# Will this change to a Trainium2 kernel pass its check?

The kernel runs 3 model parts in a row (nomic, lumina, bloom560) on the 8 cores of one Trainium2 chip. It is written with Tile and Bass and kept as a source tree under src/, which a build step joins into one file. The check builds it, runs it in the instruction-level simulator with the race detector on, and compares the outputs with a reference. The source before the change passes.

## The change

~~~diff
--- a/src/bloom/first.py
+++ b/src/bloom/first.py
@@ -5,7 +5,7 @@
 from src.lumina.mod import mod
 def gate_up(k):
     nc, pe, act, dve = k.nc, k.pe, k.act, k.dve
-    x = k.at("l_h2")[:, 0, :].rearrange("p (b j) -> p b j", b=LKB)
+    x = k.at("l_h2_0")[:, 0, :].rearrange("p (b j) -> p b j", b=LKB)
     ps = [k.bank(i)[:, 0:64].rearrange("p (f t) -> p f t", f=FB) for i in range(2)]
     pe.wait(k.free[0], k.free[1])
     for out, w in zip(ps, (k.t["l_gate"], k.t["l_up"])):
--- a/src/common/exchange.py
+++ b/src/common/exchange.py
@@ -1,10 +1,15 @@
 from contextlib import ExitStack
-ALL = [list(range(8))]
-GATHER, ROWS, SCATTER = ("R p c -> S p R c", "repeat"), ("R p c -> S (R p) c", "repeat"), ("R p s f -> s p R f", "rearrange")
+from concourse.libnrt import PhysicalAddress, get_dma_mask_from_physical, logical_to_physical_core_id
+from concourse.mybir import EngineType
+CORES = 8
+ALL = [list(range(CORES))]
+GATHER, SCATTER = ("R p c -> S p R c", "repeat"), ("R p s f -> s p R f", "rearrange")
+FIRST = ("to core 0", None)
 GROUPS = (
-    {"mod": ("l_mod", GATHER), "n_mix": ("n_recv", SCATTER), "z": ("l_zs", GATHER), "y0": ("y0_rows", ROWS)},
-    {"l_mix": ("l_recv", SCATTER), "x16": ("b_x16s", GATHER), "h2": ("l_h2", GATHER), "b_part0": ("b_px", GATHER), "b_mix": ("b_every", GATHER)},
-    {"b_parts": ("b_parts", GATHER), **{f"rs{c}": (f"l_sum{c}", SCATTER) for c in range(3)}, **{f"y1_{c}": (f"y1_rows{c}", ROWS) for c in range(3)}},
+    {"mod": ("l_mod", GATHER), "n_mix": ("n_recv", SCATTER), "z": ("l_zs", GATHER), "y0": ("y0_rows", FIRST)},
+    {"l_mix": ("l_recv", SCATTER), "x16": ("b_x16s", GATHER), **{f"h2_{q}": (f"l_h2_{q}", GATHER) for q in range(4)},
+     "b_part0": ("b_px", GATHER), "b_mix": ("b_every", GATHER)},
+    {"b_parts": ("b_parts", GATHER), **{f"rs{c}": (f"l_sum{c}", SCATTER) for c in range(3)}, **{f"y1_{c}": (f"y1_rows{c}", FIRST) for c in range(3)}},
 )
 class Exchange:
     def __init__(self, k, dram):
@@ -17,9 +22,31 @@
         self.cc = self.stack.enter_context(self.k.tc.collective(replica_groups=ALL, shared_outs=list(self.outs.values()), sems=len(self.outs)))
     def send(self, name, src):
         pattern, form = self.transfers[name][1]
-        out, sem = self.outs[name], self.cc.sems[list(self.transfers).index(name)]
+        out, sem = self._out_and_sem(name)
         inc = self.cc.remote_dma_broadcast_einops(out, src, remote_sem=sem, **{form: pattern})
         self.cc.wait_inc(sem, inc, acquire=[out])
+    def send_to_first(self, name, src):
+        out, sem = self._out_and_sem(name)
+        n = src.shape[0]
+        for arm in self.k.tc.SwitchCoreId([EngineType.Pool]):
+            rank = arm.logical % CORES
+            if rank == 0:
+                self.cc.wait_inc(sem, sum(_mask(arm, r).bit_count() for r in range(1, CORES)), acquire=[out])
+            else:
+                to = _address(arm, 0)
+                self.cc.remote_dma(out[n * rank : n * rank + n, :], src, remote_sem=sem, pid=to.pnc, routing_id=to.rid, dma_engine_mask=_mask(arm, rank))
+    def _out_and_sem(self, name):
+        return self.outs[name], self.cc.sems[list(self.transfers).index(name)]
     def close(self):
         self.stack.close()
+def _physical(arm, rank):
+    return logical_to_physical_core_id(arm.logical - arm.logical % CORES + rank, int(arm) // 128)
+def _address(arm, rank):
+    return PhysicalAddress.from_phys(_physical(arm, rank))
+def _mask(arm, rank):
+    return get_dma_mask_from_physical(_physical(arm, rank), _physical(arm, 0))
+def on_first(k, engine):
+    for arm in k.tc.SwitchCoreId([engine]):
+        if arm.logical % CORES == 0:
+            yield
 
--- a/src/common/plan.py
+++ b/src/common/plan.py
@@ -20,8 +20,8 @@
     second = lumina.work(heads["qT"].at, end(heads))
     low = bloom.persist(end(second))
     third = bloom.work(end(low))
-    h = pack(ring[f"ring{KEPT.stop}"].at, ("l_recv", (128, 8, 192), BF), ("l_h2", (128, 8, 1536), BF))
-    parts = pack(h["l_h2"].at, *((f"l_sum{c}", (128, 8, 512), BF) for c in range(3)))
+    h = pack(ring[f"ring{KEPT.stop}"].at, ("l_recv", (128, 8, 192), BF), *((f"l_h2_{q}", (128, 8, 384), BF) for q in range(4)))
+    parts = pack(h["l_h2_0"].at, *((f"l_sum{c}", (128, 8, 512), BF) for c in range(3)))
     assert end(first) <= ring["ring0"].at and end(third) <= ring[f"ring{KEPT.start}"].at and end(parts) <= SLAB
     out = [const, kept, recv1, recv2, heads, first, second, low, third, ring, h, parts]
     assert sum(map(len, out)) == len(set().union(*out)), "two buffers of one name"
--- a/src/lumina/ffn.py
+++ b/src/lumina/ffn.py
@@ -6,24 +6,24 @@
     k.t["l_units"] = units
     k.t["l_gate"], k.t["l_up"] = (lambda b, f, n=n: units[n][b // 4][:, b % 4, f * 128 : f * 128 + 128] for n in ("gate", "up"))
     k.t["l_down"] = lambda b, o: units["down"][o // 4][:, b, o % 4 * 128 : o % 4 * 128 + 128]
-def tokens(k, b, a):
-    return k.at("l_h2")[:].rearrange("p r (b j) -> p r b j", b=KB)[:, 4 * a : 4 * a + 4, b, :]
 def hidden(k, steps, side):
     nc, pe, act, dve = k.nc, k.pe, k.act, k.dve
-    for f, a in steps:
-        i = a
+    for q, f in steps:
+        i = f % 2
         banks, done = (4 + i, 6 + i), []
+        x = k.at(f"l_h2_{q}")[:].rearrange("p r (b j) -> p b r j", b=KB)
         for bank, w in zip(banks, (k.t["l_gate"], k.t["l_up"])):
+            ps = k.bank(bank)[:, 0:256]
             pe.wait(k.free[bank])
             for b in range(KB):
-                inst = nc.tensor.matmul(k.bank(bank), w(b, f), tokens(k, b, a), start=b == 0, stop=b == KB - 1)
+                inst = nc.tensor.matmul(ps, w(b, f), x[:, b], start=b == 0, stop=b == KB - 1)
             done.append(pe.tick(inst))
             if bank == banks[0]:
-                t = act.do([done[0], k.t.get(f"l_tanh{i}")], nc.scalar.activation, k.at(f"l_tanh{i}")[:], k.bank(bank), TANH, scale=0.5)
-                s = k.free[bank] = k.t[f"l_tanh{i}"] = dve.do([t], nc.vector.scalar_tensor_tensor, k.at(f"l_silu{i}")[:], k.at(f"l_tanh{i}")[:], 1.0, k.bank(bank), ADD, MUL)
+                t = act.do([done[0], k.t.get(f"l_tanh{i}")], nc.scalar.activation, k.at(f"l_tanh{i}")[:], ps, TANH, scale=0.5)
+                s = k.free[bank] = k.t[f"l_tanh{i}"] = dve.do([t], nc.vector.scalar_tensor_tensor, k.at(f"l_silu{i}")[:], k.at(f"l_tanh{i}")[:], 1.0, ps, ADD, MUL)
             next(side, None)
-        cols = slice(512 * a, 512 * a + 512)
-        k.free[banks[1]] = k.t["l_hid"] = dve.do([s, done[1]], nc.vector.scalar_tensor_tensor, k.at("l_hid")[:, f, cols], k.at(f"l_silu{i}")[:], 0.5, k.bank(banks[1]), MUL, MUL)
+        cols = slice(256 * q, 256 * q + 256)
+        k.free[banks[1]] = k.t["l_hid"] = dve.do([s, done[1]], nc.vector.scalar_tensor_tensor, k.at("l_hid")[:, f, cols], k.at(f"l_silu{i}")[:], 0.5, ps, MUL, MUL)
 def down(k, c, side):
     nc, pe, act, dve = k.nc, k.pe, k.act, k.dve
     part = k.at(f"l_part{c % 2}")
@@ -36,8 +36,8 @@
                 inst = nc.tensor.matmul(k.bank(bank), k.t["l_down"](b, 4 * c + i), k.at("l_hid")[:, b, 512 * a : 512 * a + 512], start=b == 0, stop=b == FB - 1)
             done = pe.tick(inst)
             lane, copy = (act, nc.scalar.copy) if a else (dve, nc.vector.tensor_copy)
-            dst = part[:, 4 * a : 4 * a + 4, i, :]
-            k.free[bank] = lane.do([done], copy, dst, k.bank(bank).rearrange("p (r j) -> p r j", r=4))
+            dst = part[:, :, i, 64 * a : 64 * a + 64].rearrange("p r (q j) -> p q r j", q=2)
+            k.free[bank] = lane.do([done], copy, dst, k.bank(bank).rearrange("p (q r j) -> p q r j", q=2, r=8))
             next(side, None)
     k.stream.release(k.t["l_units"]["down"][c], done)
 def rows(k, c):
--- a/src/lumina/oproj.py
+++ b/src/lumina/oproj.py
@@ -4,6 +4,8 @@
 from src.common.norm import Norm
 from src.lumina.config import EPS, KB, OWN
 from src.lumina.mod import mod
+def quarters(ap):
+    return ap.rearrange("p (q j) -> p q j", q=4)
 def transpose_mix(k):
     nc, pe = k.nc, k.pe
     flat = k.at("l_recv")[:].rearrange("p r e -> p (r e)")
@@ -22,7 +24,8 @@
     nc, pe, act, dve = k.nc, k.pe, k.act, k.dve
     keys(k, range(8), 2)
     transpose_mix(k)
-    x, xT, xb, mT = k.at("l_res"), k.at("l_xT"), k.at("l_xb"), k.at("l_mT")
+    x, xT, mT = k.at("l_res"), k.at("l_xT"), k.at("l_mT")
+    xb = k.at("l_xb")[:].rearrange("p q b j -> p b q j")
     w, gate = Weights(k, "l_o", 3, 4, 512), mod(k, 2)
     norm = Norm(k, x, k.at("l_c"), k.at("l_sq"), k.at("l_ln")[:], k.at("l_r")[:], KB, OWN, 3, EPS, (6, 7))
     pe.wait(*k.t["l_mT"].values())
@@ -35,10 +38,10 @@
         if o % 4 == 3:
             w.release(done)
         if o:
-            norm.add(o - 1, xb[:, o - 1, :], cast)
+            norm.add(o - 1, xb[:, o - 1], cast)
         ready = k.free[b] = dve.do([done], nc.vector.scalar_tensor_tensor, x[:, o, :], k.bank(b)[:, 0:OWN], gate[:, o : o + 1], xT[:, o % 6, :], MUL, ADD)
-        cast = act.do([ready], nc.scalar.copy, xb[:, o, :], x[:, o, :])
-    norm.add(KB - 1, xb[:, KB - 1, :], cast)
+        cast = act.do([ready], nc.scalar.copy, xb[:, o], quarters(x[:, o, :]))
+    norm.add(KB - 1, xb[:, KB - 1], cast)
     norm.center(ready)
     k.act.do([], nc.scalar.copy, k.at("b_x16")[:], x[:, 0:8, 0:16])
     dve.wait(norm.rstd())
@@ -48,5 +51,5 @@
     for b in range(KB):
         scaled = dve.tick(nc.vector.scalar_tensor_tensor(c[:, b, :], c[:, b, :], scale[:, b : b + 1], norm.r, MUL, MUL))
         act.wait(scaled)
-        k.t["l_xb"][b] = act.tick(nc.scalar.activation(xb[:, b, :], c[:, b, :], IDENT, bias=shift[:, b : b + 1]))
+        k.t["l_xb"][b] = act.tick(nc.scalar.activation(xb[:, b], quarters(c[:, b, :]), IDENT, bias=shift[:, b : b + 1]))
 
--- a/src/lumina/plan.py
+++ b/src/lumina/plan.py
@@ -19,10 +19,10 @@
     )
     attn = pack(at, ("l_pT0", (128, KT, 512), BF), ("l_pT1", (128, KT, 512), BF), ("b_keys", (128, 16, 2, 4, 64), BF))
     tail = pack(
-        heads, ("l_res", (128, KB, OWN), F32), ("l_xb", (128, KB, OWN), BF), ("l_c", (128, KB, OWN), F32),
-        *((f"l_{n}{i}", (128, 512), F32) for i in range(2) for n in ("tanh", "silu")), ("l_hid", (128, 4, 1024), BF),
+        heads, ("l_res", (128, KB, OWN), F32), ("l_xb", (128, 4, KB, 32), BF), ("l_c", (128, KB, OWN), F32),
+        *((f"l_{n}{i}", (128, 256), F32) for i in range(2) for n in ("tanh", "silu")), ("l_hid", (128, 4, 1024), BF),
     )
-    over = pack(tail["l_tanh0"].at, ("l_mT", (128, KB, OWN), BF), ("l_sq", (128, KB, OWN), BF))
+    over = pack(tail["l_hid"].at, ("l_mT", (128, KB, OWN), BF), ("l_sq", (128, KB, OWN), BF))
     assert tail["l_hid"].end <= attn["b_keys"].at and tail["l_res"].end <= at
     down = pack(attn["b_keys"].at, *((f"l_part{i}", (128, 8, 4, 128), BF) for i in range(2)))
     last = pack(tail["l_c"].at, ("l_yT", (128, KB, OWN), BF), *((f"l_rows{c}", (128, 512), BF) for c in range(CHUNKS)))
--- a/src/nomic/inputs.py
+++ b/src/nomic/inputs.py
@@ -24,9 +24,9 @@
         k.t["n_own"] = sem.tick(nc.sync.dma_start(own[64:80, i, :], x[bass.ds(pid * 16 + 128 * i, 16), :]))
 def load_tables(k):
     nc, sem = k.nc, Load(k.tc, "n_tab")
-    h = nc.scalar.partition_id() // 4
+    h = nc.gpsimd.partition_id() // 4
     cos, sin = k.at("n_cos"), k.at("n_sin")
     for i, hh in enumerate((h, 1 - h)):
-        load_rows(nc.scalar, sem, cos[:, 5 * i : 5 * i + 5, :], k.ins["nomic_cos"], hh, [(0, 4), (4, 5)])
-        k.t["n_tab"] = load_rows(nc.scalar, sem, sin[:, 5 * i : 5 * i + 5, 1, :], k.ins["nomic_sin"], hh, [(0, 4), (4, 5)])
+        load_rows(nc.gpsimd, sem, cos[:, 5 * i : 5 * i + 5, :], k.ins["nomic_cos"], hh, [(0, 4), (4, 5)])
+        k.t["n_tab"] = load_rows(nc.gpsimd, sem, sin[:, 5 * i : 5 * i + 5, 1, :], k.ins["nomic_sin"], hh, [(0, 4), (4, 5)])
 
--- a/src/schedule.py
+++ b/src/schedule.py
@@ -1,10 +1,11 @@
+from concourse.mybir import EngineType
 from src.bloom import attend as b_attend
 from src.bloom import cache, final, first, setup
 from src.bloom import ffn as b_ffn
 from src.common import consts, heads
 from src.common.arena import SLAB
 from src.common.core import Core
-from src.common.exchange import Exchange
+from src.common.exchange import Exchange, on_first
 from src.common.names import BF
 from src.common.plan import loads, whole
 from src.common.section import section
@@ -17,11 +18,11 @@
 from src.nomic import attend, ffn, inputs, oproj, output, qkv
 def nomic(k, ex):
     with section(k, "nomic_qkv"):
+        k.stream.feed(2, k.act)
         inputs.load_x(k)
-        k.stream.feed(2, k.act)
-        inputs.load_tables(k)
         k.nc.scalar.preload_act_table_set(k.EXP_LN)
         consts.fill(k)
+        inputs.load_tables(k)
         consts.load(k)
         heads.fill(k)
         k.stream.feed()
@@ -48,12 +49,13 @@
         fold.bias(k, 6)
         l_inputs.tables(k)
         output.run(k)
-    ex.send("y0", k.at("n_y0")[:].rearrange("p h c -> p (h c)"))
+    ex.send_to_first("y0", k.at("n_y0")[:].rearrange("p h c -> p (h c)"))
 def lumina(k, ex):
     with section(k, "lumina_qkv"):
         l_qkv.run(k)
     y0 = ex.outs["y0"]
     ex.next_group()
+    store_own_y0(k)
     store_y0(k, y0)
     with section(k, "lumina_attention"):
         setup.load(k)
@@ -62,8 +64,10 @@
     ex.send("l_mix", k.at("l_mix")[:])
     with section(k, "lumina_oproj"):
         l_oproj.run(k)
-    ex.send("h2", k.at("l_xb")[:].rearrange("p b c -> p (b c)"))
-    ex.send("x16", k.at("b_x16")[:].rearrange("p b t -> p (b t)"))
+    for q in range(4):
+        ex.send(f"h2_{q}", k.at("l_xb")[:, q, :, :].rearrange("p b j -> p (b j)"))
+        if q == 0:
+            ex.send("x16", k.at("b_x16")[:].rearrange("p b t -> p (b t)"))
     with section(k, "bloom_keys"):
         setup.run(k, 1)
         cache.keys(k, range(8, 16), 2)
@@ -74,15 +78,17 @@
         l_ffn.hidden(k, [(0, 0)], iter(()))
         first.down(k)
     ex.send("b_part0", k.at("b_part0")[:].rearrange("p b t -> p (b t)"))
+    steps = [(q, f) for q in range(4) for f in range(4)][1:]
     with section(k, "lumina_hidden1"):
-        l_ffn.hidden(k, [(0, 1)], iter(()))
+        l_ffn.hidden(k, steps[:2], iter(()))
         side = b_attend.steps(k)
-        l_ffn.hidden(k, [(1, 0), (1, 1), (2, 0), (2, 1)], side)
-        assert next(side, True), "bloom's attention has steps left"
+        l_ffn.hidden(k, steps[2:9], side)
+        for _ in side:
+            pass
     ex.send("b_mix", k.at("b_mix")[:])
     with section(k, "lumina_hidden2"):
         side = b_ffn.steps(k)
-        l_ffn.hidden(k, [(3, 0), (3, 1)], side)
+        l_ffn.hidden(k, steps[9:], side)
         for _ in side:
             pass
     ex.next_group()
@@ -100,15 +106,24 @@
 def finish(k, ex, c):
     with section(k, f"lumina_rows{c}"):
         l_ffn.rows(k, c)
-    ex.send(f"y1_{c}", k.at(f"l_rows{c}")[:])
-    rows = ex.outs[f"y1_{c}"].rearrange("(r h j) c -> r h j c", r=8, h=2)
+    ex.send_to_first(f"y1_{c}", k.at(f"l_rows{c}")[:])
+    rows, out = ex.outs[f"y1_{c}"].rearrange("(r h j) c -> r h j c", r=8, h=2), k.outs[1][:, 512 * c : 512 * c + 512]
     for h in range(2):
-        k.nc.sync.dma_start(k.outs[1][512 * h : 512 * h + 512, 512 * c : 512 * c + 512].rearrange("(r j) c -> r j c", r=8), rows[:, h, :, :])
+        k.nc.scalar.dma_start(out[512 * h : 512 * h + 64, :], k.at(f"l_rows{c}")[64 * h : 64 * h + 64, :])
+    for _ in on_first(k, EngineType.SP):
+        for h in range(2):
+            k.nc.sync.dma_start(out[512 * h + 64 : 512 * h + 512, :].rearrange("(r j) c -> r j c", r=7), rows[1:, h, :, :])
+def store_own_y0(k):
+    out, y0 = k.outs[0], k.at("n_y0")
+    for h in range(2):
+        k.nc.scalar.dma_start(out[256 + 512 * h : 320 + 512 * h, :], y0[0:64, h, :])
+        k.nc.scalar.dma_start(out[128 * h : 128 * h + 16, :], y0[64:80, h, :])
 def store_y0(k, rows):
     rows, out = rows.rearrange("(r j) (h c) -> r j h c", r=8, h=2), k.outs[0]
-    for h in range(2):
-        k.nc.scalar.dma_start(out[256 + 512 * h : 768 + 512 * h, :].rearrange("(r j) c -> r j c", r=8), rows[:, 0:64, h, :])
-        k.nc.scalar.dma_start(out[128 * h : 128 * h + 128, :].rearrange("(r j) c -> r j c", r=8), rows[:, 64:80, h, :])
+    for _ in on_first(k, EngineType.SP):
+        for h in range(2):
+            k.nc.sync.dma_start(out[320 + 512 * h : 768 + 512 * h, :].rearrange("(r j) c -> r j c", r=7), rows[1:, 0:64, h, :])
+            k.nc.sync.dma_start(out[128 * h + 16 : 128 * h + 128, :].rearrange("(r j) c -> r j c", r=7), rows[1:, 64:80, h, :])
 def run(tc, ins, outs):
     nc = tc.nc
     base = (nc.sbuf_base + 31) // 32 * 32
~~~

## Review

The diff moves l_mT and l_sq from the offset of l_tanh0 to that of l_hid, splits l_h2 into four tiles, and sends y0 straight from n_y0 while a later store_own_y0 reads n_y0 again. This look, from the hunk on src/lumina/plan.py, asks where the packed tiles lie and which asserts bound them.

~~~text
$ cat -n src/lumina/plan.py | sed -n '1,40p'
1	from src.common.arena import end, pack
2	from src.common.names import BF, F32
3	from src.common.stream import matrix
4	from src.lumina.config import KB, KT, OWN
5	CHUNKS = 3
6	def persist(at):
7	    return pack(
8	        at, ("l_cond", (128, 2, 12), F32), ("l_c12", (128, 12), BF), ("l_own", (128, 9), F32), ("l_mod", (128, 8, 9), F32), ("l_scale", (128, 2, 12), F32),
9	        ("l_shift", (128, 12), BF), ("l_w", (128, 6, 576), BF), ("l_wt", (128, 576), F32), ("l_bias", (33, 576), BF), ("l_ones", (33, 128), BF),
10	        ("l_xT", (128, 6, OWN), BF), ("l_ln", (128, OWN), F32), ("l_r", (128, OWN), F32),
11	    )
12	def work(heads, at):
13	    front = pack(
14	        at, ("l_c6", (128, 6, OWN), F32), ("l_sq6", (128, 6, OWN), BF), ("l_z", (128, 6, OWN), BF),
15	        ("l_cos", (128, KT, 32), BF), ("l_sin", (128, KT, 32), BF), ("l_gain", (128, 2, 64), BF), ("l_tabs", (128, 2, 2, KT, 64), BF),
16	        *((f"l_{n}{i}", s, t) for i in range(2) for n, s, t in (
17	            ("raw", (128, 6, 64), BF), ("ra", (128, 6, 64), BF), ("rb", (128, 6, 64), BF), ("rot", (128, 6, 64), BF),
18	            ("sqh", (128, 6, 64), BF), ("ss", (128, 6), F32), ("lnh", (128, 6), F32), ("rs", (128, 6), F32))),
19	    )
20	    attn = pack(at, ("l_pT0", (128, KT, 512), BF), ("l_pT1", (128, KT, 512), BF), ("b_keys", (128, 16, 2, 4, 64), BF))
21	    tail = pack(
22	        heads, ("l_res", (128, KB, OWN), F32), ("l_xb", (128, KB, OWN), BF), ("l_c", (128, KB, OWN), F32),
23	        *((f"l_{n}{i}", (128, 512), F32) for i in range(2) for n in ("tanh", "silu")), ("l_hid", (128, 4, 1024), BF),
24	    )
25	    over = pack(tail["l_tanh0"].at, ("l_mT", (128, KB, OWN), BF), ("l_sq", (128, KB, OWN), BF))
26	    assert tail["l_hid"].end <= attn["b_keys"].at and tail["l_res"].end <= at
27	    down = pack(attn["b_keys"].at, *((f"l_part{i}", (128, 8, 4, 128), BF) for i in range(2)))
28	    last = pack(tail["l_c"].at, ("l_yT", (128, KB, OWN), BF), *((f"l_rows{c}", (128, 512), BF) for c in range(CHUNKS)))
29	    return {**front, **attn, **tail, **over, **down, **last}
30	def loads_mod(ins):
31	    w = ins["lumina_w_mod"]
32	    return [("l_wmod", (128, 4, 384), [(0, w[u * 512 : u * 512 + 512, c * 384 : c * 384 + 384])]) for c in range(3) for u in range(3)]
33	def loads(ins):
34	    qkv = []
35	    for u in range(4):
36	        rows = slice(u * 384, u * 384 + 384)
37	        qkv.append(("l_qkv", (128, 3, 576), [(192 * i, ins[f"lumina_w_{n}"][rows, :]) for i, n in enumerate("kvq")]))
38	    ffn = [unit for n in ("gate", "up", "down") for unit in matrix(f"l_{n}", ins[f"lumina_w_{n}"], 4, 512)]
39	    return qkv, matrix("l_o", ins["lumina_w_o"], 4, 512), ffn
~~~

The lines place the tail from heads, overlapping front and attn, with l_mT and l_sq now to start at l_hid; in these lines, l_hid.end and l_res.end are asserted. From the hunk on src/common/plan.py, this look asks where heads, first and second lie, so that it is known what may share bytes with n_y0.

~~~text
$ cat -n src/common/plan.py | sed -n '1,50p'
1	from src.bloom import plan as bloom
2	from src.common.arena import SLAB, end, pack
3	from src.common.names import BF, F32
4	from src.lumina import plan as lumina
5	from src.nomic import plan as nomic
6	SLOTS, KEPT = 28, range(9, 21)
7	def whole():
8	    const = pack(0, ("ident", (128, 128), BF), ("ones", (128, 128), BF), ("rows", (128, 128), BF), ("table", (128, 128), F32), ("eps", (128, 2), F32))
9	    kept = lumina.persist(end(const))
10	    recv1 = pack(end(kept), ("l_zs", (128, 8, 768), BF), ("n_recv", (96, 8, 160), BF))
11	    recv2 = pack(
12	        end(kept), ("b_x16s", (128, 8, 128), F32), ("b_px", (128, 8, 128), F32), ("b_every", (128, 8, 16), BF), ("l_mix", (128, 8, 192), BF), ("b_parts", (128, 8, 128), F32),
13	    )
14	    heads = pack(
15	        max(end(recv1), end(recv2)), ("qT", (128, 3, 1024), BF), ("kT", (128, 3, 1280), BF), ("v", (128, 10, 3, 65), BF),
16	        *((f"{n}{i}", s, t) for i in range(2) for n, s, t in (("part", (128, 4, 3), F32), ("negm", (128, 4), BF), ("recip", (128, 4), F32))),
17	    )
18	    ring = pack(SLAB - SLOTS * 4096, *((f"ring{i}", (128, 2048), BF) for i in range(SLOTS)))
19	    first = nomic.work(end(heads))
20	    second = lumina.work(heads["qT"].at, end(heads))
21	    low = bloom.persist(end(second))
22	    third = bloom.work(end(low))
23	    h = pack(ring[f"ring{KEPT.stop}"].at, ("l_recv", (128, 8, 192), BF), ("l_h2", (128, 8, 1536), BF))
24	    parts = pack(h["l_h2"].at, *((f"l_sum{c}", (128, 8, 512), BF) for c in range(3)))
25	    assert end(first) <= ring["ring0"].at and end(third) <= ring[f"ring{KEPT.start}"].at and end(parts) <= SLAB
26	    out = [const, kept, recv1, recv2, heads, first, second, low, third, ring, h, parts]
27	    assert sum(map(len, out)) == len(set().union(*out)), "two buffers of one name"
28	    return {**const, **kept, **recv1, **recv2, **heads, **first, **second, **low, **third, **ring, **h, **parts}
29	def loads(ins):
30	    n_qkv, n_o, n_ffn = nomic.loads(ins)
31	    l_qkv, l_o, l_ffn = lumina.loads(ins)
32	    return n_qkv + lumina.loads_mod(ins) + n_o + n_ffn[:18] + l_qkv + n_ffn[18:], l_o + l_ffn + bloom.loads(ins)
~~~

Those lines put first (Nomic) after heads at the same base as Lumina's front and attn, since second has its front and attn packed from end(heads); so n_y0 can share bytes with Lumina tiles. From line 19, this look asks where nomic.work places n_y0, in order to set its bytes against front and attn of src/lumina/plan.py lines 13 to 20.

~~~text
$ cat -n src/nomic/plan.py | sed -n '1,40p'
1	from src.common.arena import end, pack
2	from src.common.names import BF, F32
3	from src.common.stream import matrix
4	from src.nomic.config import FB, KB, KT, OWN, QT
5	def work(at):
6	    keep = pack(at, ("n_own", (80, 2, 768), BF), ("n_ownT", (128, KB, OWN), BF))
7	    front = pack(
8	        end(keep), ("n_cos", (128, KT, 32), BF), ("n_sin", (128, KT, 2, 32), BF), *((f"n_{n}{i}", (128, 6, 64), BF) for i in range(2) for n in ("raw", "ra", "rb", "rot")),
9	        ("n_xT", (128, KB, KT * 128), BF), ("n_x0", (128, 5, 768), BF), ("n_x1", (128, 5, 768), BF),
10	    )
11	    attn = pack(end(keep), ("n_mix", (128, QT, 192), BF), ("n_send", (96, 8, OWN), BF), ("n_pT0", (128, KT, 384), BF), ("n_pT1", (128, KT, 384), BF))
12	    tail = pack(
13	        attn["n_pT0"].at, ("n_res", (128, KB, OWN), F32), ("n_ln", (128, OWN), F32), ("n_r", (128, OWN), F32), ("n_y0T", (128, KB, OWN), BF), ("n_y0", (80, 2, 768), BF),
14	        ("n_c", (128, KB, OWN), F32), ("n_sq", (128, KB, OWN), BF), ("n_xb", (128, KB, OWN), BF),
15	        ("n_hid", (128, FB, OWN), BF), *((f"n_{n}{i}", (128, 3, OWN), F32) for i in range(2) for n in ("tanh", "silu")),
16	    )
17	    return {**keep, **front, **attn, **tail}
18	def loads(ins):
19	    qkv = []
20	    for u in range(2):
21	        rows = slice(u * 384, u * 384 + 384)
22	        qkv.append(("n_qkv", (128, 3, 576), [(192 * i, ins[f"nomic_w_{n}"][rows, :]) for i, n in enumerate("kvq")]))
23	    ffn = []
24	    for c in range(3):
25	        for n in ("gate", "up"):
26	            ffn += matrix(f"n_{n}", ins[f"nomic_w_{n}"][:, c * 1024 : c * 1024 + 1024], 2, 1024)
27	    return qkv, matrix("n_o", ins["nomic_w_o"], 8, 256, 96), ffn + matrix("n_down", ins["nomic_w_down"], 8, 256)
~~~

The lines put n_y0 in tail, which starts at the offset of n_pT0, so it may fall on l_rot1 and l_sqh1 of front, depending on OWN, KT, QT and KB. The diff calls store_own_y0 after l_qkv.run, on k.at of n_y0; from that hunk, this look asks which of the front tiles src/lumina/qkv.py writes, on which engines.

~~~text
$ cat -n src/lumina/qkv.py | sed -n '1,75p'
1	from src.common.names import ADD, EXP, LN, MUL, SQUARE, X
2	from src.common.rotary import rotate
3	from src.lumina.config import EPS, HEADS, KT
4	def project_tile(k, t):
5	    nc, pe, act = k.nc, k.pe, k.act
6	    b0, w = 2 * (t % 2), k.at("l_w")
7	    both = k.bank(b0, n=2)
8	    pe.wait(k.free[b0], k.free[b0 + 1])
9	    for n in range(2):
10	        cols, out = slice(288 * n, 288 * n + 288), both[:, 224 + 288 * n : 512 + 288 * n]
11	        nc.tensor.matmul(out, k.at("l_ones")[:], k.at("l_bias")[:, cols], start=True, stop=False)
12	        for i in range(6):
13	            inst = nc.tensor.matmul(out, k.at("l_zs")[:, t, i * 128 : i * 128 + 128], w[:, i, cols], start=False, stop=i == 5)
14	    done = pe.tick(inst)
15	    i = t % 2
16	    kq = both[:, 224:800].rearrange("p (n c) -> p n c", c=192)[:, 0::2, :]
17	    act.wait(done, k.t.get(f"l_ss_free{i}"), k.t.get(f"l_raw_free{i}"))
18	    k.t[f"l_sq{t}"] = act.tick(nc.scalar.activation(k.at(f"l_sqh{i}")[:].rearrange("p (n h) e -> p n (h e)", h=3), kq, SQUARE))
19	    k.t[f"l_raw{t}"] = act.tick(nc.scalar.copy(k.at(f"l_raw{i}")[:].rearrange("p (n h) e -> p n (h e)", h=3), kq))
20	    k.free[b0] = k.free[b0 + 1] = act.tick(nc.scalar.copy(k.at("v")[:, t, :, 0:64], both[:, 416:608].rearrange("p (h e) -> p h e", h=HEADS)))
21	def rotate_tile(k, t):
22	    nc, act, dve, pool, i = k.nc, k.act, k.dve, k.pool, t % 2
23	    ss, ln, rs = k.at(f"l_ss{i}"), k.at(f"l_lnh{i}"), k.at(f"l_rs{i}")
24	    k.t[f"l_ss_free{i}"] = summed = dve.do([k.t[f"l_sq{t}"]], nc.vector.tensor_reduce, ss[:], k.at(f"l_sqh{i}")[:], X, ADD)
25	    done = act.do([summed], nc.scalar.activation, ln[:], ss[:], LN, scale=1.0 / 64, bias=k.eps[EPS])
26	    scale = act.do([done, k.t.get(f"l_rs_free{i}")], nc.scalar.activation, rs[:], ln[:], EXP, scale=-0.5)
27	    for n in range(2):
28	        rows = slice(3 * n, 3 * n + 3)
29	        raw, a, b = (k.at(f"l_{name}{i}")[:, rows, :] for name in ("raw", "ra", "rb"))
30	        tabs = k.at("l_tabs")[:, n]
31	        done = rotate(k, raw, a, b, a, tabs[:, 0, t, :], tabs[:, 1, t, :], 3, "(i two)", k.t[f"l_raw{t}"], k.t.get(f"l_rs_free{i}"))
32	    k.t[f"l_raw_free{i}"] = done
33	    a, rot = k.at(f"l_ra{i}"), k.at(f"l_rot{i}")
34	    k.t[f"l_rot{t}"] = k.t[f"l_rs_free{i}"] = pool.do(
35	        [done, scale, k.t.get(f"l_rot_free{i}"), pool.now], nc.gpsimd.tensor_tensor, rot[:], a[:], rs[:].unsqueeze(2).to_broadcast([128, 6, 64]), MUL)
36	def transpose_heads(k, t):
37	    nc, pe, b = k.nc, k.pe, 4 + t % 2
38	    ps = k.bank(b, k.at("l_rot0").dtype)[0:64, 0:768].rearrange("p (h c) -> p h c", h=6)
39	    pe.wait(k.t[f"l_rot{t}"], k.free[b])
40	    for h in range(6):
41	        inst = nc.tensor.transpose(ps[:, h, :], k.at(f"l_rot{t % 2}")[:, h, :], k.ident)
42	    done = k.t[f"l_rot_free{t % 2}"] = pe.tick(inst)
43	    keys = k.dve.do([done], nc.vector.tensor_copy, k.at("kT")[0:64, :, t * 128 : t * 128 + 128], ps[:, 0:3, :])
44	    k.t["heads"] = k.free[b] = k.act.do([done, keys], nc.scalar.copy, k.at("qT")[0:64, :, t * 128 : t * 128 + 128], ps[:, 3:6, :])
45	def run(k):
46	    k.pe.wait(k.t["l_w"], k.t["l_bias"], k.t["l_ones"])
47	    for t in range(KT + 2):
48	        if t < KT:
49	            project_tile(k, t)
50	        if t > 1:
51	            transpose_heads(k, t - 2)
52	        if t < KT:
53	            rotate_tile(k, t)
~~~

The offsets of n_y0 and of the front tiles depend on OWN, KT, QT and KB, whose values were not printed. From the imports in both plan files, this look asks what these constants are and how pack in src/common/arena.py aligns, as well as where n_y0 is named in src.

~~~text
$ grep -rnE '^(.*\b(OWN|KT|QT|KB|FB|SLAB|TOKENS)\b.* = .*[0-9].*)$|n_y0|def pack|def end|// 32|Buf\(|def at\b' src
src/bloom/config.py:17:KB = D // 128
src/schedule.py:51:    ex.send("y0", k.at("n_y0")[:].rearrange("p h c -> p (h c)"))
src/schedule.py:114:    base = (nc.sbuf_base + 31) // 32 * 32
src/common/arena.py:2:SLAB = 212_736
src/common/arena.py:10:        self.end = at + (n + 31) // 32 * 32
src/common/arena.py:11:def pack(at, *rows):
src/common/arena.py:18:def end(plan):
src/common/arena.py:26:    def at(self, name):
src/common/linear.py:8:    def at(self, b, col):
src/nomic/config.py:8:KB = D // 128
src/nomic/config.py:9:FB = FF // 128
src/nomic/config.py:11:QT, KT = 5, 10
src/nomic/config.py:12:OWN = 160
src/nomic/output.py:5:    y0T, y0 = k.at("n_y0T"), k.at("n_y0")
src/nomic/output.py:9:        pe.wait(k.t["n_y0T"][KB - 1], k.free[b])
src/nomic/plan.py:13:        attn["n_pT0"].at, ("n_res", (128, KB, OWN), F32), ("n_ln", (128, OWN), F32), ("n_r", (128, OWN), F32), ("n_y0T", (128, KB, OWN), BF), ("n_y0", (80, 2, 768), BF),
src/nomic/ffn.py:36:    y0T, gain, bias = k.at("n_y0T"), k.vec("nomic_g_m"), k.vec("nomic_b_m")
src/nomic/ffn.py:37:    k.t["n_y0T"] = {}
src/nomic/ffn.py:40:        k.t["n_y0T"][b] = act.do([scaled], nc.scalar.activation, y0T[:, b, :], x[:, b, :], IDENT, bias=bias[:, b : b + 1])
src/nomic/attend.py:7:def pack(k):
src/lumina/config.py:13:KB = D // 128
src/lumina/config.py:14:FB = 4
src/lumina/config.py:16:QT = KT = 8
src/lumina/config.py:17:OWN = 128
src/lumina/z.py:6:    y0T = k.at("n_y0T")[:].rearrange("p b (h j) -> p b h j", h=2)[:, :, :, 0:64]
src/lumina/z.py:10:        dve.wait(k.t["n_y0T"][b + 2])
~~~

Answered: Lumina's OWN is 128, KT 8; Nomic's OWN 160, QT 5, KT 10, and the ra1, rb1, rot1 and sqh1 tiles are written in run. Hazards named: n_y0 overwritten before store_own_y0 reads it; that DMA against later writers; l_mT moved; acquire on core 0 alone; h2 sends. This look, from src/common/arena.py:11, asks how tiles are packed and tracked.

~~~text
$ cat -n src/common/arena.py | sed -n '1,50p'
1	from src.common.names import BF, F32
2	SLAB = 212_736
3	BYTES = {BF: 2, F32: 4}
4	class Buffer:
5	    def __init__(self, at, shape, dtype):
6	        self.at, self.shape, self.dtype = at, shape, dtype
7	        n = BYTES[dtype]
8	        for s in shape[1:]:
9	            n *= s
10	        self.end = at + (n + 31) // 32 * 32
11	def pack(at, *rows):
12	    out = {}
13	    for name, shape, dtype in rows:
14	        out[name] = Buffer(at, list(shape), dtype)
15	        at = out[name].end
16	    assert at <= SLAB, f"{name} ends at {at}"
17	    return out
18	def end(plan):
19	    return max(b.end for b in plan.values())
20	class Arena:
21	    def __init__(self, nc, base, plan):
22	        self.nc, self.base, self.plan = nc, base, plan
23	        self.tensors, self.used = {}, {}
24	        self.psum = [nc.alloc_psum_tensor(f"banks{i}", [128, 1024], F32) for i in range(0, 8, 2)]
25	        self.bank_free = [None] * 8
26	    def at(self, name):
27	        if name not in self.tensors:
28	            b = self.plan[name]
29	            self.tensors[name] = self.nc.alloc_sbuf_tensor_at(name, b.shape, b.dtype, offset=self.base + b.at)
30	        self.used[name] = self.tensors[name]
31	        return self.used[name]
32	    def bank(self, i, dtype=F32, n=1):
33	        self.used[f"banks{i // 2}"] = self.psum[i // 2]
34	        ap = self.psum[i // 2][:, i % 2 * 512 : (i % 2 + n) * 512]
35	        return ap if dtype == F32 else ap.bitcast(dtype)
~~~

The lines of src/lumina/qkv.py show Act, DVE, Pool and PE working on the front tiles through explicit ticks, and src/schedule.py wraps the stages in section from src/common/section.py. This look asks what section does at its start and end, since that bears on whether the DMA of store_own_y0 is ordered with the code on either side.

~~~text
$ grep -rnE . src/common/section.py
1:from contextlib import contextmanager
2:@contextmanager
3:def section(k, name):
4:    done = {}
5:    with k.tc.tile_critical(name=name, done=done):
6:        k.arena.used.clear()
7:        yield
8:        k.pool.wait(k.pe.now, k.act.now, k.dve.now, k.pool.now)
9:        k.nc.gpsimd.nop().then_inc(k.mark, 1)
10:        done[k.mark, 1] = [t[:] for t in k.arena.used.values()]
~~~

Arena rounds each tile to 32 bytes and takes raw tensors at fixed offsets; section is a tile_critical. With these, n_y0 is at 16512 to 19584 past end(heads), and l_ra1 to l_rs1 at 16224 to 19392. Question: does anything in the library check stale tensors?

~~~text
$ grep -rnE 'def tile_critical|alloc_sbuf_tensor_at|[Uu]ninit|stale|overwritten|another tensor|released tile|class .*(Race|BadRead|Uninit|Poison)' lib/concourse
(library or docs, not printed)
~~~

The arena's alloc_sbuf_tensor_at in src/common/arena.py line 29 gives tensors at shared offsets, so overlap is legal to the arena; whether the check notices a tensor read after another overwrote its bytes is open. This look, from the same line, asks what docs say of overlapping raw tensors, criticals and the simulator's read checks.

~~~text
$ grep -rnE 'tile_critical|[Uu]ninit|stale|overlap|another tensor|alloc_sbuf_tensor_at|unwritten' docs
(library or docs, not printed)
~~~

The results pointed to lib/concourse/race_detector.pyi lines 41 to 112 and the check_uninitialized_reads flag at lib/concourse/timeline_sim.py line 176; neither hit showed a check for overwritten raw tensors. This look, from that flag, asks how the library reacts when a tensor is read after another took its bytes.

~~~text
$ grep -rnE 'check_uninitialized_reads|[Uu]ninitialized (read|memory|SBUF)|clobber|(different|other|overlapping) (raw )?tensors?\b|last writer|no longer (holds|owns)|allocated over|overlap.*alloc_sbuf|invalidate' lib/concourse
(library or docs, not printed)
~~~

The grep pointed to lib/concourse/bass_interp_rust.pyi lines 453 to 465: the interpreter's last-writer tracker has a flag, on by default, under which a read raises if it meets bytes unwritten or last written through another tensor. Following that, this look asks what the lines around it say of its reach and whether it can be switched off.

~~~text
$ cat -n lib/concourse/bass_interp_rust.pyi | sed -n '440,480p'
(library or docs, not printed)
~~~

Whether the DMA is ordered after the section's writes is open; if it is not, a race may be named first. From section in src/common/section.py lines 5 to 10, this look asks what docs/programming-models/02-tile.md says of critical sections, done and raw tensors whose bytes overlap.

~~~text
$ grep -rnE '[Cc]ritical section|tile_critical|done=|raw tensor|alloc_sbuf' docs/programming-models/02-tile.md
grep: docs/programming-models/02-tile.md: No such file or directory
~~~

The stub lines show the tracker, by default, raising when a read finds bytes last written through another tensor. The second query, on how docs treat critical sections, found no file at its path, so that stays unanswered. The handling of raw tensors across sections and the other hazards remain open. Does the check raise on the read of n_y0?

## Verdict

1. The change adds store_own_y0, which reads n_y0 from SBUF after l_qkv.run. Before, store_y0 read the received rows after that section, and n_y0 was read by the send before it.
2. Offsets from end(heads), src/nomic/plan.py: n_own 3072 + n_ownT 1920 + n_mix 1920 + n_send 2560 = 9472 for n_pT0; then n_res 3840 + n_ln 640 + n_r 640 + n_y0T 1920 = 7040, so n_y0 is 16512 to 19584.
3. src/lumina/plan.py, same base: l_c6 3072 + l_sq6 1536 + l_z 1536 + l_cos 512 + l_sin 512 + l_gain 256 + l_tabs 4096 = 11520. Set 0 takes 5 * 768 + 3 * 32 = 3936, so l_raw1 starts at 15456, l_ra1 at 16224, l_rb1 at 16992, l_rot1 at 17760, l_sqh1 at 18528.
4. src/lumina/qkv.py lines 18, 19 and 24 to 35 write these for odd t. The last Act copy (line 44) follows PE's wait on l_rot7, so the later scalar-queue read likely meets finished writes: a bad read rather than a race.
5. By the tracker stub (lines 461 to 463), a read of bytes last written through another tensor raises unless the check is turned off. This weighs most and likely fires.
6. l_mT and l_sq take 6144 of l_hid's 8192 bytes; their order against earlier and later users is open. Also open: send_to_first's counts, gpsimd table loads, h2 order, and later writers over n_y0.

Forecast: bad read.

## The check

~~~text
tile_stack_nomic_lumina_bloom560.py: 44 modules, 1530 lines
E   concourse.bass_interp.WorkerFailure: Worker process crashed during simulation: 2 (exit code 1), 3 (exit code 1), 4 (exit code 1), 5 (exit code 1), 6 (exit code 1), 7 (exit code 1), 8 (exit code 1)
E   Worker 2 raised RuntimeError: Attempt to read data for sbuf tensor timed_kernel/n_y0_2433 (id: 102) accessed memory that's potentially conflicting with
E     - timed_kernel/l_ra1_3048 (debug: Some(OpDebugInfo(OpDebugInfoData { op_name: None, tensorizer_id: None, filename: Some("tile_stack_nomic_lumina_bloom560.py"), lineno: Some(39), bass_funcname: Some("common_arena__Arena.at"), kernel_name: Some("test_tile_stack_nomic_lumina_bloom560:timed_kernel"), 
E     - timed_kernel/l_rb1_3049 (debug: Some(OpDebugInfo(OpDebugInfoData { op_name: None, tensorizer_id: None, filename: Some("tile_stack_nomic_lumina_bloom560.py"), lineno: Some(39), bass_funcname: Some("common_arena__Arena.at"), kernel_name: Some("test_tile_stack_nomic_lumina_bloom560:timed_kernel"), 
E     - timed_kernel/l_rot1_3061 (debug: Some(OpDebugInfo(OpDebugInfoData { op_name: None, tensorizer_id: None, filename: Some("tile_stack_nomic_lumina_bloom560.py"), lineno: Some(39), bass_funcname: Some("common_arena__Arena.at"), kernel_name: Some("test_tile_stack_nomic_lumina_bloom560:timed_kernel"), 
E    [len(self.mem_ids) = 191]
E   caused by RuntimeError: in instruction I-3443: OpDebugInfo(OpDebugInfoData { op_name: None, tensorizer_id: None, filename: Some("tile_stack_nomic_lumina_bloom560.py"), lineno: Some(1501), bass_funcname: Some("schedule__store_own_y0"), kernel_name: Some("test_tile_stack_nomic_lumina_bloom560:timed_kernel"), 
E   (The other workers' errors are in this exception's `raised`, and on stderr.)
1 failed
~~~

## Finding the cause

Worker 2's message names n_y0 read in store_own_y0 where l_ra1, l_rb1 and l_rot1 hold the bytes; workers 2 to 8 are listed as crashed. From the schedule hunk, this look asks how the send of y0, l_qkv.run, next_group and store_own_y0 follow each other in the changed src/schedule.py.

~~~text
$ cat -n src/schedule.py | sed -n '19,80p'
19	def nomic(k, ex):
20	    with section(k, "nomic_qkv"):
21	        k.stream.feed(2, k.act)
22	        inputs.load_x(k)
23	        k.nc.scalar.preload_act_table_set(k.EXP_LN)
24	        consts.fill(k)
25	        inputs.load_tables(k)
26	        consts.load(k)
27	        heads.fill(k)
28	        k.stream.feed()
29	        k.pe.wait(k.t["const"])
30	        qkv.run(k)
31	        consts.table(k, 4)
32	        mod.silu(k)
33	        k.nc.scalar.preload_act_table_set(k.EXP_LN)
34	        mod.product(k, 5)
35	        fold.fill(k)
36	    ex.send("mod", k.at("l_own")[:])
37	    with section(k, "nomic_attention"):
38	        attend.run(k)
39	    ex.send("n_mix", k.at("n_send")[:])
40	    with section(k, "nomic_tail"):
41	        heads.clear_max(k)
42	        oproj.run(k)
43	        ffn.run(k)
44	        k.nc.scalar.preload_act_table_set(k.EXP_LN)
45	        z.run(k)
46	    ex.send("z", k.at("l_z")[:].rearrange("p b c -> p (b c)"))
47	    with section(k, "nomic_rows"):
48	        l_inputs.load(k)
49	        fold.bias(k, 6)
50	        l_inputs.tables(k)
51	        output.run(k)
52	    ex.send_to_first("y0", k.at("n_y0")[:].rearrange("p h c -> p (h c)"))
53	def lumina(k, ex):
54	    with section(k, "lumina_qkv"):
55	        l_qkv.run(k)
56	    y0 = ex.outs["y0"]
57	    ex.next_group()
58	    store_own_y0(k)
59	    store_y0(k, y0)
60	    with section(k, "lumina_attention"):
61	        setup.load(k)
62	        cache.load(k)
63	        l_attend.run(k)
64	    ex.send("l_mix", k.at("l_mix")[:])
65	    with section(k, "lumina_oproj"):
66	        l_oproj.run(k)
67	    for q in range(4):
68	        ex.send(f"h2_{q}", k.at("l_xb")[:, q, :, :].rearrange("p b j -> p (b j)"))
69	        if q == 0:
70	            ex.send("x16", k.at("b_x16")[:].rearrange("p b t -> p (b t)"))
71	    with section(k, "bloom_keys"):
72	        setup.run(k, 1)
73	        cache.keys(k, range(8, 16), 2)
74	def lumina_ffn_and_bloom(k, ex):
75	    with section(k, "lumina_hidden0"):
76	        l_ffn.take(k)
77	        first.gate_up(k)
78	        l_ffn.hidden(k, [(0, 0)], iter(()))
79	        first.down(k)
80	    ex.send("b_part0", k.at("b_part0")[:].rearrange("p b t -> p (b t)"))
~~~

One way is to put the read of n_y0 before l_qkv.run; the section's writes over n_y0 must then wait for that DMA. This look, from tile_critical in src/common/section.py line 5, asks which lines of lib/concourse/tile_rust.pyi speak of a critical's waits on earlier accesses.

~~~text
$ grep -rnE 'tile_critical|[Cc]ritical section' lib/concourse/tile_rust.pyi
(library or docs, not printed)
~~~

Answered: the y0 send at line 52 precedes l_qkv.run at line 55, and store_own_y0 at line 58 follows both it and next_group. The second result pointed to lib/concourse/tile_rust.pyi line 849 for tile_critical. This look asks how a critical waits for accesses traced before it, such as a DMA read.

~~~text
$ cat -n lib/concourse/tile_rust.pyi | sed -n '845,905p'
(library or docs, not printed)
~~~

From the send_to_first hunk in src/common/exchange.py, this look asks which lines of src place dma_start on the scalar queue.

~~~text
$ grep -rnE 'scalar\.dma_start|feed\(|k\.act\)|store_own_y0|send_to_first|next_group' src
src/schedule.py:21:        k.stream.feed(2, k.act)
src/schedule.py:28:        k.stream.feed()
src/schedule.py:52:    ex.send_to_first("y0", k.at("n_y0")[:].rearrange("p h c -> p (h c)"))
src/schedule.py:57:    ex.next_group()
src/schedule.py:58:    store_own_y0(k)
src/schedule.py:94:    ex.next_group()
src/schedule.py:109:    ex.send_to_first(f"y1_{c}", k.at(f"l_rows{c}")[:])
src/schedule.py:112:        k.nc.scalar.dma_start(out[512 * h : 512 * h + 64, :], k.at(f"l_rows{c}")[64 * h : 64 * h + 64, :])
src/schedule.py:116:def store_own_y0(k):
src/schedule.py:119:        k.nc.scalar.dma_start(out[256 + 512 * h : 320 + 512 * h, :], y0[0:64, h, :])
src/schedule.py:120:        k.nc.scalar.dma_start(out[128 * h : 128 * h + 16, :], y0[64:80, h, :])
src/schedule.py:135:        ex.next_group()
src/common/stream.py:20:    def feed(self, most=1000, lane=None):
src/common/stream.py:46:        self.feed()
src/common/exchange.py:17:    def next_group(self):
src/common/exchange.py:28:    def send_to_first(self, name, src):
src/lumina/inputs.py:9:            sem.tick(nc.scalar.dma_start(k.at(f"l_{name}")[64 * h : 64 * h + 64], src))
src/lumina/inputs.py:11:        k.t["l_tab"] = sem.tick(nc.scalar.dma_start(k.at("l_gain")[:, i, :], k.ins[f"lumina_g_{name}n"][:].partition_broadcast(128)))
~~~

The stub shows only the signature of tile_critical, so its wait on earlier accesses was not answered by these lines. The grep shows store_own_y0 called at src/schedule.py line 58 alone, and the y0 send at line 52. Does moving the call ahead of l_qkv.run pass the check?

The message names a read of n_y0 in store_own_y0 that meets bytes last written through l_ra1, l_rb1 and l_rot1. From end(heads), n_y0 lies at 16512 to 19584, while l_ra1 starts at 16224, l_rb1 at 16992 and l_rot1 at 17760. In src/schedule.py, output.run at line 51 belongs to the section that fills n_y0, the send at line 52 reads it on cores 1 to 7, l_qkv.run at line 55 writes the Lumina tiles over it, and store_own_y0 at line 58 reads it afterwards. The call that the change added after next_group set it off: the old store_y0 took these rows from the received y0 in its place. The own rows need no arrival, so the store can follow the send before the section.

~~~diff
--- a/src/schedule.py
+++ b/src/schedule.py
@@ -50,12 +50,12 @@
         l_inputs.tables(k)
         output.run(k)
     ex.send_to_first("y0", k.at("n_y0")[:].rearrange("p h c -> p (h c)"))
+    store_own_y0(k)
 def lumina(k, ex):
     with section(k, "lumina_qkv"):
         l_qkv.run(k)
     y0 = ex.outs["y0"]
     ex.next_group()
-    store_own_y0(k)
     store_y0(k, y0)
     with section(k, "lumina_attention"):
         setup.load(k)
~~~

The check likely passes: the four own-row DMAs read n_y0 before lumina_qkv writes its bytes, and that section likely waits for them as it does for the send. The lesser risk is a fault in the moved l_mT or in send_to_first, which the earlier crash may have hidden.

~~~text
tile_stack_nomic_lumina_bloom560.py: 44 modules, 1530 lines
Relative error of output 0 in the simulator: 3.198e-03
Relative error of output 1 in the simulator: 3.837e-03
Relative error of output 2 in the simulator: 5.371e-03
1 passed
~~~

The fix was run again with one part left out at a time (lines of the changed kernel):
- src/schedule.py:53: needed; without it: E   AssertionError: relative error 3.536481e-01 > 2e-2 in output 0
- src/schedule.py:58: needed; without it: E   concourse.bass_interp.WorkerFailure: Worker process crashed during simulation: 1 (exit code 1), 2 (exit code 1), 3 (exit code 1), 4 (exit code 1), 5 (exit code 1), 6 (exit code 1), 7 (exit code 1)

## Why

The change made store_own_y0 in src/schedule.py read n_y0 after l_qkv.run. Counted from the end of the heads tiles, src/nomic/plan.py puts n_y0 at bytes 16512 to 19584, and src/lumina/plan.py puts l_ra1 at 16224, l_rb1 at 16992 and l_rot1 at 17760. src/lumina/qkv.py uses these three for odd t, so Lumina's data stood in bytes of n_y0 when it was read. Worker 2's message named that read in conflict with those three tiles. With the call moved directly after the y0 send, ahead of the lumina_qkv section, the check passed; keeping the later call as well crashed workers again, and leaving out the earlier one gave a relative error of 0.354 in output 0.

In these runs, reads of n_y0 traced before l_qkv.run held, and a read traced after it failed.

Read before the verdict: src/lumina/plan.py:1-40, src/common/plan.py:1-50, src/nomic/plan.py:1-40, src/lumina/qkv.py:1-75, src/common/arena.py:1-50, lib/concourse/bass_interp_rust.pyi:440-480.
